# Will this change to a Trainium2 kernel pass its check?

The kernel runs 3 model parts in a row (falcon3, mt5d, qwen306) on the 8 cores of one Trainium2 chip. It is written with Tile and Bass and kept as a source tree under src/, which a build step joins into one file. The check builds it, runs it in the instruction-level simulator with the race detector on, and compares the outputs with a reference. The source before the change passes.

## The change

~~~diff
--- a/src/falcon3/front.py
+++ b/src/falcon3/front.py
@@ -99,26 +99,27 @@
     transpose_x(k)
     token_factors(k)
     halves(k)
-    s.uses("P", p.x_rows, p.wk, p.wv, p.xT)
+    project_q(k, 0)
+    s.uses("P", p.x_rows, p.wk, p.wv, p.wq, p.xT, k.bank[4])
     s.uses("VA", p.x_rows, p.small, p.junk, *k.bank[0:4], k.bank[7])
-def second(k):
+def second(k, then):
     p, s = k.f, k.section
-    project_q(k, 0)
     turn_tables(k)
     k.c.turn_cols(k, k.bank[0], None)
+    then((k.P, k.P.n))
     q = project_q(k, 1)
+    p.k_in = turn(k, p.k_pair[:], p.k, None)
     p.q_in = turn(k, k.bank[4][:].rearrange("p (h n) -> p h n", h=2), p.q, q)
+    s.uses("V", p.k_pair, p.k)
     s.uses("P", p.xT, p.wq, p.diag, p.cos_rows, p.sin_rows)
     s.uses("VA", p.small, p.rbc, p.t1, p.t2, p.cos, p.sin, p.q, k.bank[2], k.bank[3], k.bank[4], k.bank[7])
 def third(k):
     p, s = k.f, k.section
-    p.k_in = turn(k, p.k_pair[:], p.k, None)
     v = p.v_pair[:].rearrange("p d (t n) -> p t d n", t=2)
     for t in range(2):
         last = k.act.activation(p.v[:, t, :].rearrange("p (d n) -> p d n", d=2), v[:, t], ACT.Copy, scale=p.small[:, t:t + 1])
     p.v_in = k.A.up(last)
     s.finish(p.v_in, p.v, p.v_pair)
-    s.uses("V", p.k_pair, p.t1, p.t2, p.cos, p.sin)
     s.uses("P", p.k, p.q)
     s.uses("VA", p.small)
 
--- a/src/schedule.py
+++ b/src/schedule.py
@@ -22,14 +22,12 @@
         k.c.load(k)
         k.c.load_core(k)
         load.qkv(k)
-        load.wo(k)
-        load.gate_up(k, 0)
         k.c.make_rest(k)
         front.first(k)
         k.section.uses("PVAG", *k.c.first)
     front.send_halves(k)
     with Section(k):
-        front.second(k)
+        front.second(k, lambda mark: (k.w.hold(mark), load.wo(k), load.gate_up(k, 0)))
         k.section.uses("PVA", *k.c.second)
     with Section(k):
         front.third(k)
~~~

## Review

The change moves project_q(k, 0) into front.first, the k turn into front.second, and the wo and gate_up(0) loads behind a hold. What do the first 80 lines of src/falcon3/front.py define for these tiles and helpers?

~~~text
$ cat -n src/falcon3/front.py | sed -n '1,80p'
1	from src.common import norms
2	from src.common.arena import BF16
3	from src.common.kernel import ACT, ALU, ds
4	from src.common.warm import warm
5	from src.falcon3.config import DIM
6	def transpose_x(k):
7	    p, c = k.f, k.c
8	    p.xT_in, free = [], {}
9	    for i in range(8):
10	        t, q = i // 4, i % 4
11	        b = k.bank[q].bitcast(BF16)
12	        k.P.wait(p.x_in[t], c.ident_in, free.get(q))
13	        for m in range(4):
14	            full = k.pe.transpose(b[:, 128 * m:128 * m + 128], p.x_rows[:, t, 4 * q + m::16], c.ident[:])
15	        full = k.P.up(full)
16	        out = p.xT[:, 4 * q:4 * q + 4, 128 * t:128 * t + 128]
17	        if i % 2 == 0:
18	            k.V.wait(full, p.gain_in)
19	            gain = p.gain[:, 4 * q:4 * q + 4].unsqueeze(2).to_broadcast([128, 4, 128])
20	            free[q] = k.V.up(k.dve.tensor_tensor(out, b[:, 0:512].rearrange("p (m n) -> p m n", m=4), gain, ALU.mult))
21	        else:
22	            k.A.wait(full, p.gain_in)
23	            for m in range(4):
24	                last = k.act.activation(out[:, m, :], b[:, 128 * m:128 * m + 128], ACT.Copy, scale=p.gain[:, 4 * q + m:4 * q + m + 1])
25	            free[q] = k.A.up(last)
26	        if t:
27	            p.xT_in.append(free[q])
28	def own_x(k):
29	    p = k.f
30	    b = k.bank[3].bitcast(BF16)
31	    for m in range(2):
32	        for t in range(2):
33	            full = k.pe.transpose(b[:, 256 * m + 128 * t:256 * m + 128 * t + 128], p.x_rows[:, t, ds(k.rank * 256 + m, 128, 2)], k.c.ident[:])
34	    k.A.wait(k.P.up(full))
35	    p.own_done = k.A.up(k.act.copy(p.x_ownT[:], b[:, 0:512].rearrange("p (m n) -> p m n", m=2)))
36	    k.section.finish(p.own_done, p.x_ownT, k.bank[3])
37	def token_factors(k):
38	    p, ssq = k.f, None
39	    k.A.wait(k.c.ones_in)
40	    for t in range(2):
41	        k.A.wait(p.x_in[t], ssq)
42	        ssq = k.A.up(k.act.activation(p.junk[:], p.x_rows[:, t, :], ACT.Square, accum_out=p.small[:, t:t + 1]))
43	    p.factors_in = norms.rsqrt(k, p.small[:, 0:2], p.small[:, 0:2], DIM, ssq)
44	def turn_tables(k):
45	    p, c = k.f, k.c
46	    k.P.wait(c.ones_in, p.xT_in[2])
47	    for t, bank in enumerate((7, 2)):
48	        rows = norms.across(k, p.rbc[:, 128 * t:128 * t + 128], p.small[:, t:t + 1], p.diag, k.bank[bank], t, p.factors_in)
49	    b = k.bank[3].bitcast(BF16)
50	    k.P.wait(c.rows_in, p.xT_in[3])
51	    for i, src in enumerate((p.cos_rows, p.sin_rows)):
52	        for t in range(2):
53	            full = k.pe.transpose(b[:, 256 * i + 128 * t:256 * i + 128 * t + 128], src[:, t, :], c.ident[:])
54	    k.V.wait(k.P.up(full), rows)
55	    for i, out in enumerate((p.cos, p.sin)):
56	        for t in range(2):
57	            last = k.dve.tensor_tensor(out[:, t::2], b[:, 256 * i + 128 * t:256 * i + 128 * t + 128], p.rbc[:, t::2], ALU.mult)
58	    p.turn_ready = k.V.up(last)
59	def project_q(k, h):
60	    p = k.f
61	    k.P.wait(p.w_in["q"][h])
62	    for j in range(8 * h, 8 * h + 8):
63	        for m in range(2):
64	            mm = k.pe.matmul(k.bank[4][:, 256 * m:256 * m + 256], p.wq[:, j, 128 * m:128 * m + 128], p.xT[:, j, :],
65	                             start=j == 0 and m == 0, stop=j == 15, skip_group_check=True)
66	    return k.P.up(mm)
67	def halves(k):
68	    p = k.f
69	    for j in range(16):
70	        k.P.wait(p.w_in["k"][j // 8], p.xT_in[j // 4])
71	        mm = k.pe.matmul(k.bank[5][:, 0:256], p.wk[:, j, :], p.xT[:, j, :], start=j == 0, stop=j == 15)
72	    k.V.wait(k.P.up(mm))
73	    k.section.finish(k.V.up(k.dve.tensor_copy(p.k_half[:], k.bank[5][:, 0:256])), p.k_half, k.bank[5])
74	    for j in range(16):
75	        k.P.wait(p.w_in["v"][j // 8])
76	        for t in range(2):
77	            mm = k.pe.matmul(k.bank[6][:, 128 * t:128 * t + 128], p.xT[:, j, 128 * t:128 * t + 128], p.wv[:, j, :],
78	                             start=j == 0 and t == 0, stop=j == 15, skip_group_check=True)
79	    k.A.wait(k.P.up(mm))
80	    k.section.finish(k.A.up(k.act.copy(p.v_half[:], k.bank[6][:, 0:256])), p.v_half, k.bank[6])
~~~

Lines 1 to 80 show project_q(k, h) accumulating in k.bank[4] with start at j == 0 and stop at j == 15, and halves writing banks 5 and 6 with a finish on each. How do send_halves, turn, first, second and third in the rest of src/falcon3/front.py use these tiles?

~~~text
$ cat -n src/falcon3/front.py | sed -n '80,140p'
80	    k.section.finish(k.A.up(k.act.copy(p.v_half[:], k.bank[6][:, 0:256])), p.v_half, k.bank[6])
81	def send_halves(k):
82	    p = k.f
83	    for name in "kv":
84	        dst, src = getattr(p, name + "_pair"), getattr(p, name + "_half")
85	        k.x.to_pair(dst[:], lambda i: dst[:, i, :], src[:])
86	def turn(k, src, out, full):
87	    p = k.f
88	    k.V.wait(full, p.turn_ready)
89	    k.dve.tensor_tensor(p.t1[:], src, p.cos[:].unsqueeze(1).to_broadcast([128, 2, 256]), ALU.mult)
90	    both = k.V.up(k.dve.tensor_tensor(p.t2[:], src, p.sin[:].unsqueeze(1).to_broadcast([128, 2, 256]), ALU.mult))
91	    k.V.wait(both)
92	    k.dve.tensor_tensor(out[:, 0, :], p.t1[:, 0, :], p.t2[:, 1, :], ALU.subtract)
93	    done = k.V.up(k.dve.tensor_tensor(out[:, 1, :], p.t1[:, 1, :], p.t2[:, 0, :], ALU.add))
94	    k.V.wait(done)
95	    return done
96	def first(k):
97	    p, s = k.f, k.section
98	    warm(k, 7, 5)
99	    transpose_x(k)
100	    token_factors(k)
101	    halves(k)
102	    s.uses("P", p.x_rows, p.wk, p.wv, p.xT)
103	    s.uses("VA", p.x_rows, p.small, p.junk, *k.bank[0:4], k.bank[7])
104	def second(k):
105	    p, s = k.f, k.section
106	    project_q(k, 0)
107	    turn_tables(k)
108	    k.c.turn_cols(k, k.bank[0], None)
109	    q = project_q(k, 1)
110	    p.q_in = turn(k, k.bank[4][:].rearrange("p (h n) -> p h n", h=2), p.q, q)
111	    s.uses("P", p.xT, p.wq, p.diag, p.cos_rows, p.sin_rows)
112	    s.uses("VA", p.small, p.rbc, p.t1, p.t2, p.cos, p.sin, p.q, k.bank[2], k.bank[3], k.bank[4], k.bank[7])
113	def third(k):
114	    p, s = k.f, k.section
115	    p.k_in = turn(k, p.k_pair[:], p.k, None)
116	    v = p.v_pair[:].rearrange("p d (t n) -> p t d n", t=2)
117	    for t in range(2):
118	        last = k.act.activation(p.v[:, t, :].rearrange("p (d n) -> p d n", d=2), v[:, t], ACT.Copy, scale=p.small[:, t:t + 1])
119	    p.v_in = k.A.up(last)
120	    s.finish(p.v_in, p.v, p.v_pair)
121	    s.uses("V", p.k_pair, p.t1, p.t2, p.cos, p.sin)
122	    s.uses("P", p.k, p.q)
123	    s.uses("VA", p.small)
~~~

Lines 80 to 123 show turn reading p.k_pair without any explicit wait on to_pair, ending in a wait on done. The source order in schedule.py decides sections and loads. Where do the Sections, loads and sends of falcon3 fall in src/schedule.py?

~~~text
$ cat -n src/schedule.py | sed -n '1,80p'
1	from src.common.consts import Consts
2	from src.common.exchange import Exchange
3	from src.common.kernel import Kernel
4	from src.common.lines import Section
5	from src.common.norms import Columns
6	from src.common.warm import warm
7	from src.falcon3 import attention, down, ffn, front, load, plan, reduce, wo
8	from src.mt5d import attention as m_attention, cross, ffn as m_ffn, load as m_load, memory, out, plan as m_plan, qkv, reduce as m_reduce
9	from src.qwen306 import attention as q_attention, cache, ffn as q_ffn, load as q_load, plan as q_plan, qkv as q_qkv
10	LN_EXP, SILU, GELU = "natural_log_exp_and_others", "silu_and_others", "gelu_apprx_tanh_and_others"
11	def tables(k, name):
12	    k.act.preload_act_table_set(name)
13	def falcon3(k):
14	    p = k.f
15	    with Section(k):
16	        tables(k, LN_EXP)
17	        k.rank = k.pe.partition_id()
18	        load.x(k)
19	        k.c.make(k)
20	        load.gain(k)
21	        load.turn_rows(k)
22	        k.c.load(k)
23	        k.c.load_core(k)
24	        load.qkv(k)
25	        load.wo(k)
26	        load.gate_up(k, 0)
27	        k.c.make_rest(k)
28	        front.first(k)
29	        k.section.uses("PVAG", *k.c.first)
30	    front.send_halves(k)
31	    with Section(k):
32	        front.second(k)
33	        k.section.uses("PVA", *k.c.second)
34	    with Section(k):
35	        front.third(k)
36	        attention.start(k)
37	        front.own_x(k)
38	        warm(k, 7, 2)
39	        attention.first(k)
40	        k.section.uses("P", p.x_rows, k.c.ident)
41	        k.section.uses("V", k.c.causal)
42	    attention.send(k, 0)
43	    with Section(k):
44	        attention.second(k)
45	    attention.send(k, 1)
46	    with Section(k):
47	        warm(k, 4, 14)
48	    for t in range(2):
49	        with Section(k):
50	            if t == 0:
51	                k.w.hold_sent(p.mix[1])
52	                load.gate_up(k, 1, "gate")
53	            wo.run(k, t)
54	        wo.send(k, t)
55	    with Section(k):
56	        wo.squares(k)
57	        wo.residual(k)
58	        k.w.hold(warm(k, 4, 23))
59	        load.gate_up(k, 1, "up")
60	    wo.send_squares(k)
61	    wo.send_residual(k)
62	    with Section(k):
63	        ffn.start(k, 0)
64	    with Section(k):
65	        ffn.start(k, 1)
66	        k.w.depth = 6
67	        for group in (2, 3):
68	            load.gate_up(k, group)
69	        load.down(k)
70	        m_load.first(k, "kvq")
71	        m_load.memory(k)
72	        m_load.second(k)
73	        ffn.finish(k, lambda: tables(k, SILU))
74	        down.first(k)
75	        down.product(k, (4, 5))
76	    down.send(k, 0)
77	def mt5d(k):
78	    p = k.m
79	    with Section(k):
80	        down.product(k, range(6, 13))
~~~

The diff relies on k.w.hold, Section.uses, Section.finish and to_pair, whose bodies are not yet printed. In which files and lines of src/ are these functions defined?

~~~text
$ grep -rnE '\.hold\(|def hold|def uses|def finish|def to_pair|class Section|def up\(|def wait\(' src
src/schedule.py:58:        k.w.hold(warm(k, 4, 23))
src/schedule.py:82:        k.w.hold(k.f.tile_in[9])
src/common/lines.py:5:    def up(self, ins, by=1):
src/common/lines.py:13:    def wait(self, *marks):
src/common/lines.py:21:class Section:
src/common/lines.py:31:    def finish(self, mark, *tensors):
src/common/lines.py:34:    def uses(self, engines, *tensors):
src/common/stream.py:17:    def hold(self, *marks):
src/common/stream.py:19:    def hold_sent(self, tensor):
src/common/stream.py:23:    def hold_for(self, *tensors):
src/common/exchange.py:24:    def to_pair(self, dst, slot, src):
src/falcon3/ffn.py:46:def finish(k, behind):
~~~

The grep placed Section, finish, uses, up and wait in src/common/lines.py and hold in src/common/stream.py; schedule.py puts send_halves between the first and second Section. What does src/common/lines.py do for marks, waits and the end of a Section?

~~~text
$ cat -n src/common/lines.py | sed -n '1,80p'
1	class Counter:
2	    def __init__(self, k, name):
3	        self.sem, self.n, self.base = k.tc.alloc_semaphore(name), 0, 0
4	        k.counters.append(self)
5	    def up(self, ins, by=1):
6	        ins.then_inc(self.sem, by)
7	        self.n += by
8	        return self, self.n
9	class Line(Counter):
10	    def __init__(self, k, eng, name):
11	        super().__init__(k, name)
12	        self.eng, self.seen, self.name = eng, {}, name
13	    def wait(self, *marks):
14	        for m in marks:
15	            if m is None:
16	                continue
17	            who, n = m
18	            if n > who.base and n > self.seen.get(who, 0):
19	                self.eng.wait_ge(who.sem, n - who.base)
20	                self.seen[who] = n
21	class Section:
22	    def __init__(self, k):
23	        self.k, self.done, self.rest = k, {}, {}
24	    def __enter__(self):
25	        for c in self.k.counters:
26	            c.base = c.n
27	        self.body = self.k.tc.tile_critical(done=self.done)
28	        self.body.__enter__()
29	        self.k.section = self
30	        return self
31	    def finish(self, mark, *tensors):
32	        who, n = mark
33	        self.done.setdefault((who.sem, n - who.base), []).extend(t[:] for t in tensors)
34	    def uses(self, engines, *tensors):
35	        for t in tensors:
36	            self.rest.setdefault(id(t), (t, set()))[1].update(engines)
37	    def __exit__(self, *exc):
38	        if exc[0] is None:
39	            for c in self.k.counters:
40	                if c.n > c.base:
41	                    self.finish((c, c.n))
42	            for t, engines in self.rest.values():
43	                lines = [getattr(self.k, e) for e in engines]
44	                lines = [c for c in lines if c.n > c.base]
45	                assert lines, f"no engine of {engines} has a mark here: {t.name}"
46	                for c in lines:
47	                    self.finish((c, c.n), t)
48	        self.k.section = None
49	        return self.body.__exit__(*exc)
~~~

lines.py shows that __enter__ sets each base to the count, wait skips marks at or below base, and __exit__ asserts that an engine named in uses has a mark in the section. What does hold in src/common/stream.py do with a mark, and on which engine do the weight loads run?

~~~text
$ cat -n src/common/stream.py | sed -n '1,80p'
1	from src.common.lines import Counter
2	DEPTH = 6
3	class Stream:
4	    def __init__(self, k):
5	        self.k, self.line = k, k.S
6	        self.slots = [Counter(k, f"w{i}") for i in range(DEPTH)]
7	        self.depth, self.marks = 4, []
8	    def load(self, tensor, dst, src):
9	        slot = self.slots[len(self.marks) % DEPTH]
10	        self.line.wait((slot, slot.n))
11	        if len(self.marks) >= self.depth:
12	            self.line.wait(self.marks[-self.depth])
13	        mark = slot.up(self.line.eng.dma_start(out=dst, in_=src), 16)
14	        self.marks.append(mark)
15	        self.k.section.finish(mark, tensor)
16	        return mark
17	    def hold(self, *marks):
18	        self.line.wait(*marks)
19	    def hold_sent(self, tensor):
20	        sp = self.line.eng
21	        sp.clobber_nop([sp.lower_ap(tensor[:])])
22	        self.k.section.uses("P", tensor)
23	    def hold_for(self, *tensors):
24	        sp = self.line.eng
25	        sp.keepalive_nop([sp.lower_ap(t[:]) for t in tensors])
26	        self.k.section.uses("P", *tensors)
27	class Batch:
28	    def __init__(self, k, name, engine):
29	        self.k, self.count, self.tensors, self.engine = k, Counter(k, name), {}, engine
30	    def load(self, tensor, dst, src):
31	        self.count.up(self.engine.dma_start(out=dst, in_=src), 16)
32	        self.tensors[id(tensor)] = tensor
33	    def close(self):
34	        mark = (self.count, self.count.n)
35	        self.k.section.finish(mark, *self.tensors.values())
36	        return mark
~~~

stream.py shows that load waits for slot counts and marks[-depth] on k.S and finishes the tensor with its mark, and that hold is one wait on k.S. The changed order also moves the wo and gate_up(0) loads behind send_halves. What engine and semaphores does to_pair in src/common/exchange.py use?

~~~text
$ cat -n src/common/exchange.py | sed -n '1,80p'
1	from concourse import mybir
2	from concourse.libnrt import ArmIdentity, get_dma_mask_from_physical
3	ARMS = 128
4	def core_of(arm, rank):
5	    first = int(arm) - int(arm) % 8
6	    chip = [ArmIdentity(first + q, n=ARMS) for q in range(8)]
7	    return next(a.pa for a in chip if a.logical % 8 == rank)
8	def route(arm, source, target):
9	    return get_dma_mask_from_physical(core_of(arm, source).phys, core_of(arm, target).phys)
10	class Exchange:
11	    def __init__(self, k, sems, shared):
12	        self.tc = k.tc
13	        self.block = k.tc.collective(replica_groups=[list(range(8))], sems=sems, shared_outs=shared)
14	        self.cc = self.block.__enter__()
15	        self.free = list(self.cc.sems)
16	    def send(self, dst, src, block, **pattern):
17	        sem = self.free.pop(0)
18	        inc = self.cc.remote_dma_broadcast_einops(dst, src, remote_sem=sem, **pattern)
19	        self.cc.wait_inc(sem, inc, acquire=[dst], block_collective=block)
20	    def gather(self, dst, src, pattern, block=False):
21	        self.send(dst, src, block, repeat=pattern)
22	    def scatter(self, dst, src, pattern, block=False):
23	        self.send(dst, src, block, rearrange=pattern)
24	    def to_pair(self, dst, slot, src):
25	        sem = self.free.pop(0)
26	        for arm in self.tc.SwitchCoreId([mybir.EngineType.Pool], n=ARMS):
27	            rank = arm.logical % 8
28	            for target in (rank, rank ^ 1):
29	                to = core_of(arm, target)
30	                self.cc.remote_dma(slot(rank % 2), src, remote_sem=sem, pid=to.pnc, routing_id=to.rid, dma_engine_mask=route(arm, rank, target))
31	            self.cc.wait_inc(sem, sum(route(arm, r, rank).bit_count() for r in (rank, rank ^ 1)), acquire=[dst])
32	    def to_first(self, dst, slot, src):
33	        sem = self.free.pop(0)
34	        for arm in self.tc.SwitchCoreId([mybir.EngineType.Pool], n=ARMS):
35	            rank, target = arm.logical % 8, core_of(arm, 0)
36	            self.cc.remote_dma(slot(rank), src, remote_sem=sem, pid=target.pnc, routing_id=target.rid,
37	                               dma_engine_mask=route(arm, rank, 0))
38	            if rank == 0:
39	                self.cc.wait_inc(sem, sum(route(arm, r, 0).bit_count() for r in range(8)), acquire=[dst])
40	    def close(self):
41	        self.block.__exit__(None, None, None)
~~~

exchange.py shows to_pair on Pool via SwitchCoreId with remote_dma and wait_inc that acquires dst, one semaphore for each call. Which lines of lib/concourse define wait_inc, so that the waiting engine for k_pair can be read?

~~~text
$ grep -rnE 'def wait_inc|def tile_critical|def remote_dma|def collective|block_collective|def clobber_nop|class .*[Cc]ritical' lib/concourse
(library or docs, not printed)
~~~

The grep pointed to lib/concourse/tile.py lines 727 to 806 for wait_inc. Where does a wait_inc that does not block execute, and what does it order?

~~~text
$ cat -n lib/concourse/tile.py | sed -n '727,806p'
(library or docs, not printed)
~~~

tile.py's wait_inc text says that a marker on one of a block's own semaphores (not a kept one), without block_collective, executes nothing itself, and that what this core afterwards reads from or writes to a buffer named in acquire= waits for the arrivals, as do some other instructions listed there. The first and second lists of k.c and turn_cols come from src/common/consts.py, from which schedule.py imports Consts. What do the lines of src/common/consts.py load, and which tensors are listed in first and second?

~~~text
$ cat -n src/common/consts.py | sed -n '1,80p'
1	import numpy as np
2	from src.common.arena import BF16, F32
3	from src.common.kernel import ALU, ds
4	from src.common.stages import END, F_FRONT
5	NEG = -1.0e30
6	LIFE = (F_FRONT, END)
7	EPS = 1.0e-6
8	ROWS = (("falcon3_g_m", 1), ("mt5d_g_a", 3), ("mt5d_g_c", 3), ("mt5d_g_m", 3), ("qwen306_g_a", 4), ("qwen306_g_m", 4))
9	R = 18
10	def per_core_table():
11	    t = np.zeros((8, 128, 2), np.float32)
12	    for c in range(8):
13	        t[c, :, 0] = 24 * c + np.arange(128) % 32
14	        t[c, :, 1] = float(c == 0)
15	    return t
16	class Consts:
17	    def __init__(self, k):
18	        region = k.arena.region("K")
19	        take = lambda name, shape, dtype: region.take("c_" + name, shape, dtype, LIFE)
20	        self.gap = take("gap", [128, 128], F32)
21	        self.ident_f, self.ident = take("ident_f", [128, 128], F32), take("ident", [128, 128], BF16)
22	        self.ones_f, self.ones = take("ones_f", [128, 128], F32), take("ones", [128, 128], BF16)
23	        self.causal = take("causal", [128, 256], F32)
24	        self.turn = take("turn", [128, 128], F32)
25	        self.pair = take("pair", [128, 16], F32)
26	        self.zero = take("zero", [128, 512], BF16)
27	        self.core = take("core", [128, 2], F32)
28	        self.key_at = take("key_at", [128, 192], F32)
29	        self.eps = take("eps", [128, 1], F32)
30	        self.rows = take("rows", [R + 2, 256], BF16)
31	        self.cols = take("cols", [128, 4, R + 2], F32)
32	        self.table = k.nc.inline_tensor(per_core_table(), "t_core")
33	        self.first = (self.gap, self.ident_f, self.ident, self.ones_f, self.ones, self.causal, self.turn, self.pair, self.key_at, self.eps)
34	        self.second = (self.ident_f, self.ident, self.ones_f, self.rows, self.cols)
35	        self.at, at = {}, 0
36	        for name, n in ROWS:
37	            self.at[name] = (at, at + n)
38	            at += n
39	    def col(self, name):
40	        lo, hi = self.at[name]
41	        return self.cols[:, 0:2, lo:hi].rearrange("p m r -> p r m")
42	    def head(self, i, j):
43	        return self.cols[:, 2 + j, R + i:R + i + 1]
44	    def load(self, k):
45	        b, ins = k.batch[1], k.ins
46	        for name, n in ROWS:
47	            lo, hi = self.at[name]
48	            b.load(self.rows, self.rows[lo:hi, :], ins[name].rearrange("(r n) -> r n", r=n))
49	        for j, (gain, part) in enumerate((("qwen306_g_qn", "qwen306_cos"), ("qwen306_g_kn", "qwen306_sin"))):
50	            b.load(self.rows, self.rows[R:R + 1, 128 * j:128 * j + 128], ins[gain].rearrange("(r n) -> r n", r=1))
51	            for h in (0, 64):
52	                b.load(self.rows, self.rows[R + 1:R + 2, 128 * j + h:128 * j + h + 64], ins[part][:, :])
53	        self.rows_in = b.close()
54	    def load_core(self, k):
55	        b = k.batch[2]
56	        b.load(self.core, self.core[:], self.table[ds(k.pool.partition_id(), 1), :, :].rearrange("c p n -> (c p) n"))
57	        self.core_in = b.close()
58	    def make(self, k):
59	        line, g, v = k.G, k.pool, k.dve
60	        gap = line.up(g.iota(self.gap[:], [[1, 128]], base=0, channel_multiplier=-1, allow_small_or_imprecise_dtypes=True))
61	        k.V.wait(gap)
62	        v.tensor_scalar(self.ident[:], self.gap[:], 0.0, None, ALU.is_equal)
63	        self.ident_in = k.V.up(v.tensor_scalar(self.ident_f[:], self.gap[:], 0.0, None, ALU.is_equal))
64	        self.zero_in = line.up(g.memset(self.zero[:], 0.0))
65	        g.memset(self.ones_f[:], 1.0)
66	        g.memset(self.ones[:], 1.0)
67	        self.ones_in = line.up(g.memset(self.eps[:], EPS))
68	        g.memset(self.causal[:, 0:128], 0.0)
69	        self.iotas = line.up(g.iota(self.key_at[:], [[1, 192]], base=0, channel_multiplier=0, allow_small_or_imprecise_dtypes=True))
70	        for q in range(4):
71	            rows = self.pair[32 * q:32 * q + 32, :]
72	            k.G.wait(self.iotas)
73	            self.iotas = line.up(g.iota(rows, [[-2, 16]], base=8 * q, channel_multiplier=1, allow_small_or_imprecise_dtypes=True))
74	    def turn_cols(self, k, bank, free):
75	        k.P.wait(self.rows_in, self.ident_in, free)
76	        b, n = bank.bitcast(BF16), R + 2
77	        views = (self.rows[:, 0::2], self.rows[:, 1::2], self.rows[:, 0:128], self.rows[:, 128:256])
78	        for i, view in enumerate(views):
79	            full = k.pe.transpose(b[:, n * i:n * i + n], view, self.ident[0:n, 0:n])
80	        k.V.wait(k.P.up(full))
~~~

consts.py lists ident_f, ident, ones_f, rows and cols for the second Section, and turn_cols marks P at line 80 after its transposes. On which engines do k.P, k.S and the batches run in src/common/kernel.py?

~~~text
$ cat -n src/common/kernel.py | sed -n '1,60p'
1	import concourse.bass as bass
2	from concourse import mybir
3	from src.common.arena import BF16, Arena
4	from src.common.lines import Line
5	from src.common.stream import Batch, Stream
6	ACT = mybir.ActivationFunctionType
7	ALU = mybir.AluOpType
8	X = mybir.AxisListType.X
9	ds = bass.ds
10	class Kernel:
11	    def __init__(self, tc, ins, outs):
12	        self.tc, self.nc, self.ins, self.outs = tc, tc.nc, ins, outs
13	        self.counters, self.section = [], None
14	        nc = tc.nc
15	        self.P, self.A, self.V, self.G, self.S = (Line(self, e, n) for e, n in (
16	            (nc.tensor, "pe"), (nc.scalar, "act"), (nc.vector, "dve"), (nc.gpsimd, "pool"), (nc.sync, "sp")))
17	        self.pe, self.act, self.dve, self.pool, self.sp = nc.tensor, nc.scalar, nc.vector, nc.gpsimd, nc.sync
18	        self.arena = Arena(nc)
19	        self.bank = self.arena.bank
20	        self.w = Stream(self)
21	        self.batch = [Batch(self, f"c{i}", e) for i, e in enumerate((nc.scalar, nc.scalar, nc.gpsimd))]
22	        self.y0_all = nc.dram_tensor("y0_all", [256, 2048], BF16)
23	        self.y1_all = nc.dram_tensor("y1_all", [192, 768], BF16)
24	        self.tail_all = nc.dram_tensor("tail_all", [256, 384], BF16)
~~~

kernel.py puts S on nc.sync, the batches on nc.scalar twice and nc.gpsimd. Which engines and marks do rsqrt and across in src/common/norms.py use, since token_factors sets p.factors_in in the first Section and turn_tables hands it to across in the second?

~~~text
$ cat -n src/common/norms.py | sed -n '1,28p'
1	from src.common.kernel import ACT, ALU
2	from src.common.warm import warm
3	def rsqrt(k, out, total, dim, after):
4	    k.A.wait(after)
5	    k.A.wait(k.A.up(k.act.activation(out, total, ACT.Ln, bias=k.c.eps[0:out.shape[0], :], scale=1.0 / dim)))
6	    return k.A.up(k.act.activation(out, out, ACT.Exp, scale=-0.5))
7	def across(k, out, col, diag, bank, t, after):
8	    c = k.c
9	    k.V.wait(after)
10	    d = k.V.up(k.dve.tensor_scalar(diag[:, t, :], c.ident_f[:], col, None, ALU.mult))
11	    k.P.wait(d)
12	    mm = k.P.up(k.pe.matmul(bank[:, 0:128], c.ones_f[:], diag[:, t, :], start=True, stop=True))
13	    k.A.wait(mm)
14	    return k.A.up(k.act.copy(out, bank[:, 0:128]))
15	class Columns:
16	    def __init__(self, k, tiles, tokens, dim, sq, gained, factor):
17	        self.k, self.tiles, self.tokens, self.dim = k, tiles, tokens, dim
18	        self.sq, self.gained, self.factor, self.read = sq, gained, factor, None
19	    def begin(self, x, gain, after, out=None):
20	        k = self.k
21	        r = self.tiles // 2
22	        out = self.gained if out is None else out
23	        k.V.wait(after)
24	        wide = k.c.col(gain).unsqueeze(3).to_broadcast([128, r, 2, self.tokens])
25	        split = "p (r m) n -> p r m n"
26	        self.ready = k.V.up(k.dve.tensor_tensor(out[:].rearrange(split, m=2), x.rearrange(split, m=2), wide, ALU.mult))
27	        k.A.wait(after, self.read)
28	        self.squares = k.A.up(k.act.activation(self.sq[:], x, ACT.Square))
~~~

norms.py lines 7 to 14 put the waits inside across. No read line leaves a moved access unordered. Does the changed kernel pass the check?

## Verdict

1. The change moves project_q(k, 0) into the first Section, the k turn ahead of the q turn in the second, and the wo and gate_up(0) loads behind a hold there.
2. Bank 4: project_q(0) opens the accumulation, project_q(1) continues it. Between them turn_tables uses banks 7, 2, 3 and turn_cols bank 0. P is marked after project_q(0) and bank 4 is listed under it.
3. Its inputs: halves waits on P for the four xT_in marks; project_q waits for w_in["q"][0].
4. k_pair: turn gets None as its mark, before as after the change, and to_pair announces the arrival by wait_inc with acquire; the first V read waits for arrival. Pool sends precede this Section and need nothing from it.
5. t1 and t2: turn ends in a wait on done, and turn_ready covers cos and sin, so the q turn overwrites nothing live. p.k is listed under V.
6. Loads: stream marks list the tensors.
7. The hold weighs most: S waits for the P mark of turn_cols (consts.py line 80), which needs V, A and scalar-queue loads, no later S load. It comes out free of a cycle.

Forecast: passes.

## The check

~~~text
tile_stack_falcon3_mt5d_qwen306.py: 41 modules, 1786 lines
Relative error of output 0 in the simulator: 4.798e-03
Relative error of output 1 in the simulator: 7.653e-03
Relative error of output 2 in the simulator: 7.531e-03
1 passed
~~~

## What the pass rests on

The run passed with relative errors of 4.798e-03, 7.653e-03 and 7.531e-03. Front.py line 61 waits for w_in["q"][h], a mark that lines.py line 18 skipped while project_q(k, 0) stood in the second Section. Does the changed kernel fail once that wait is gone?

The wait at front.py line 61 guards the read of f_wq by the moved matmuls. In the first Section load.qkv starts that load, and Tile adds no wait between instructions of one body. Before the change the mark was not above the base and the edge of the second Section ordered the read. P otherwise waits in halves for the k and v loads, which stand ahead of the q loads and do not prove their end. Without the wait the matmuls of project_q(k, 0) should race with the DMA into f_wq.

~~~diff
--- a/src/falcon3/front.py
+++ b/src/falcon3/front.py
@@ -58,7 +58,6 @@
     p.turn_ready = k.V.up(last)
 def project_q(k, h):
     p = k.f
-    k.P.wait(p.w_in["q"][h])
     for j in range(8 * h, 8 * h + 8):
         for m in range(2):
             mm = k.pe.matmul(k.bank[4][:, 256 * m:256 * m + 256], p.wq[:, j, 128 * m:128 * m + 128], p.xT[:, j, :],
~~~

The build should succeed, and the race detector should stop the run with a RaceCondition on f_wq between the DMA write from nc.sync and the PE matmul; less likely, an uninitialized read of f_wq is reported first.

~~~text
tile_stack_falcon3_mt5d_qwen306.py: 41 modules, 1785 lines
E   concourse.bass_interp.WorkerRaceCondition: Worker process crashed during simulation: 1 (exit code 1), 2 (exit code 1), 3 (exit code 1), 4 (exit code 1), 5 (exit code 1), 6 (exit code 1), 7 (exit code 1), 8 (exit code 1)
E   Worker 1 raised bass_rust.RaceCondition: Single-core race (core 0)
E   READ(timed_kernel/f_wq_110) without proper synchronization with prior op WRITE(timed_kernel/f_wq_110) that updates w0 to 32, but this READ only waited on w0 >= 16. The prior op is SDMA packets on HWDGE queue of SP (qSPDynamicHW) engines 0,1,2,3,4,5,6,7,8,9,10,11,12,13,14,15 (#6 on engine 0).
E   Prior Instruction I-333 :  SP DMACopy wait:S[w2]>=16 out=[dt.bfloat16@timed_kernel/f_wq_110_set:[[4096, 128], [1, 2048]]] in=[dt.bfloat16@falcon3_w_q_set:[[4096, 128], [1, 2048]]] queue=qSPDynamicHW mode=Copy oob_is_err=True cce_op=AluOpType.bypass single_packet=False ant_dge_precooked=True  update:S[w0]+=16 layer=timed_kernel
E   Current Instruction I-490 :  PE Matmult out=[dt.float32@bank4_set:[[512, 128], [1, 256]]] in=[dt.bfloat16@timed_kernel/f_xT_109_set:[[4096, 128], [1, 256]], dt.bfloat16@timed_kernel/f_wq_110_set:[[4096, 128], [1, 128]]] start_tensor_calc=True stop_tensor_calc=False tile_size=(128, 128) tile_position=(0, 0)  layer=timed_kernel
E   Prior WRITE AP: PhysicalAccessPattern(ap=[[4096, 128], [1, 2048]], offset=0, dtype=dt.bfloat16, dynamic_ap_info=None, memref='timed_kernel/f_wq_110', memsetref='timed_kernel/f_wq_110_set', shape_register=None, bass_ap=None)
E   Current READ AP: PhysicalAccessPattern(ap=[[4096, 128], [1, 128]], offset=0, dtype=dt.bfloat16, dynamic_ap_info=None, memref='timed_kernel/f_wq_110', memsetref='timed_kernel/f_wq_110_set', shape_register=None, bass_ap=None)
E   Shadow view of prior WRITE:33
E   Shadow view of current READ:198
E   Prior Instruction Traceback:
E     File "test_sim_stack_falcon3_mt5d_qwen306.py", line 1161, in test_tile_stack_falcon3_mt5d_qwen306
E       _rtest()
E     File "test_sim_stack_falcon3_mt5d_qwen306.py", line 867, in test_tile_stack_falcon3_mt5d_qwen306
E       _ret = tile_stack_falcon3_mt5d_qwen306_kernel(tc, ins, outs)
E     File "src/main.py:6, in tile_stack_falcon3_mt5d_qwen306_kernel
E       schedule__run(tc, ins, outs)
E     File "src/schedule.py:186, in schedule__run
E       schedule__falcon3(k)
E     File "src/schedule.py:24, in schedule__falcon3
E       falcon3_load__qkv(k)
E     File "src/falcon3/load.py:16, in falcon3_load__qkv
E       p.w_in[n].append(k.w.load(w, w[:, 8 * h:8 * h + 8, :], src[:, 8 * h:8 * h + 8, :]))
E     File "src/common/stream.py:13, in load
E       mark = slot.up(self.line.eng.dma_start(out=dst, in_=src), 16)
E   Current Instruction Traceback:
E     File "test_sim_stack_falcon3_mt5d_qwen306.py", line 1161, in test_tile_stack_falcon3_mt5d_qwen306
E       _rtest()
E     File "test_sim_stack_falcon3_mt5d_qwen306.py", line 867, in test_tile_stack_falcon3_mt5d_qwen306
E       _ret = tile_stack_falcon3_mt5d_qwen306_kernel(tc, ins, outs)
E     File "src/main.py:6, in tile_stack_falcon3_mt5d_qwen306_kernel
E       schedule__run(tc, ins, outs)
E     File "src/schedule.py:186, in schedule__run
E       schedule__falcon3(k)
E     File "src/schedule.py:26, in schedule__falcon3
E       falcon3_front__first(k)
E     File "src/falcon3/front.py:101, in falcon3_front__first
E       falcon3_front__project_q(k, 0)
E     File "src/falcon3/front.py:63, in falcon3_front__project_q
E       mm = k.pe.matmul(k.bank[4][:, 256 * m:256 * m + 256], p.wq[:, j, 128 * m:128 * m + 128], p.xT[:, j, :],
E   caused by RuntimeError: in instruction I-490: OpDebugInfo(OpDebugInfoData { op_name: None, tensorizer_id: None, filename: Some("tile_stack_falcon3_mt5d_qwen306.py"), lineno: Some(616), bass_funcname: Some("falcon3_front__project_q"), kernel_name: Some("test_tile_stack_falcon3_mt5d_qwen306:timed_kernel"), 
E   (The other workers' errors are in this exception's `raised`, and on stderr.)
1 failed
~~~

## Why

In src/falcon3/front.py the change puts project_q(k, 0) into the Section in which load.qkv starts the DMA into f_wq on the SP queue. There the mark w_in["q"][0] lies above the base, so Line.wait emits a wait by PE for w0 to reach 32. The changed kernel passed; with line 61 removed, the race detector reported a RaceCondition on f_wq: the PE matmul had waited for w0 >= 16, while the DMA updates w0 to 32. The runs do not isolate the k turn, the hold on SP or the accumulation in bank 4 across two Sections.

In these runs the first-half read of f_wq held in the Section of its load with the wait on w0 and failed there without it; the source before the change passed with that read one Section later, where Line.wait skips the mark.

Read before the verdict: src/falcon3/front.py:1-80, src/falcon3/front.py:80-140, src/schedule.py:1-80, src/common/lines.py:1-80, src/common/stream.py:1-80, src/common/exchange.py:1-80, lib/concourse/tile.py:727-806, src/common/consts.py:1-80, src/common/kernel.py:1-60, src/common/norms.py:1-28.
